# Will this change to a Trainium2 kernel pass its check?

The kernel runs 3 model parts in a row (ditxl, bertb, codegen350) on the 8 cores of one Trainium2 chip. It is written with Tile and Bass and kept as a source tree under src/, which a build step joins into one file. The check builds it, runs it in the instruction-level simulator with the race detector on, and compares the outputs with a reference. The source before the change passes.

## The change

~~~diff
--- a/src/bertb/config.py
+++ b/src/bertb/config.py
@@ -8,6 +8,6 @@
     return rank if rank < 6 else rank - 6
 B_V, B_O, G_A, B_A, B_DOWN, G_M, B_M, B_Q, B_K = 0, 6, 12, 18, 24, 30, 36, 42, 44
 C_GA, C_BA, C_UP, C_DOWN, ROWS = 46, 54, 62, 66, 74
-BROWS, WQKV, WO = 20, 22, 25
-WUP, WDN = (26, 27, 28, 29), (30, 31, 32, 36)
+BROWS, WQKV, WO = 18, 20, 23
+WUP, WDN = (26, 28, 29, 30), (31, 32, 33, 35)
 
--- a/src/codegen350/config.py
+++ b/src/codegen350/config.py
@@ -5,5 +5,5 @@
 EPS = 1e-5
 PIECE = 24
 GROUP = 8
-KEYS, WO, WQKV, VALUES, WUP, WDN = (35, 37, 33, 34), 38, 39, (42, 43, 44, 45), 46, 47
+KEYS, WO, WQKV, VALUES, WUP, WDN = (27, 34, 24, 25), 39, 36, (42, 43, 44, 45), 40, 41
 
--- a/src/codegen350/plan.py
+++ b/src/codegen350/plan.py
@@ -17,8 +17,9 @@
     return run(
         at,
         ("c_ya", [128, 8, XC, 48], BF, "boproj", "cqkv"), *((f"c_v{i}", CACHE, BF, "boproj", "cattn") for i in range(4)),
-        ("c_wqkv", [128, 3, KC, 128], BF, "boproj", "cqkv"),
     )
+def wqkv(at):
+    return run(at, ("c_wqkv", [128, 3, KC, 128], BF, "bup", "cqkv"))
 def wo(at):
     return run(at, ("c_wo", [128, D], BF, "boproj", "cout"))
 def weights(at):
--- a/src/common/sems.py
+++ b/src/common/sems.py
@@ -1,6 +1,6 @@
 from src.common.stream import NAMES as STREAM
 DITXL = (
-    "rows_m rows_1 rows_d co_pe co_dve md_pe md_act md_dve md_h md_ha x_m1 x_m2 sd_pe sd_dve sd_act x_st ln_nm ln_ev ln_evd ln_tp qk_pe qk_act qk_dve qv_pe qv_act qt_pe qt_act qt_dve own_pe own_dve "
+    "w_q w_v b1_pe b1_dve rows_m rows_1 rows_d co_pe co_dve md_pe md_act md_dve md_h md_ha x_m1 x_m2 sd_pe sd_dve sd_act x_st ln_nm ln_ev ln_evd ln_tp qk_pe qk_act qk_dve qv_pe qv_act qt_pe qt_act qt_dve own_pe own_dve "
     "x_mix0 x_mix1 op_pe op_dve op_act x_h2_00 x_h2_01 x_h2_02 x_h2_10 x_h2_11 x_h2_12 up_pe up_act dn_pe dn_dve "
     "x_ff_00 x_ff_01 x_ff_02 x_ff_10 x_ff_11 x_ff_12 rd_pe rd_dve "
     "ro_pe ro_act x_y0_0 x_y0_1"
@@ -11,5 +11,5 @@
 CODEGEN350 = (
     "rows_c cr_pe cr_dve ck_pe ck_act ck_dve x_hand_c cl_pe cl_dve cl_act cq_pe cq_dve cq_act cs_pe cs_dve cs_act cf_pe cf_act cf_dve x_part x_out"
 ).split()
-NAMES = ["su_pool", "su_fix", "hf_dve", "end", "sent", "sent_ff", "sent0", "own0", "sent1", "own1", "at_pe", "at_max", "at_row", "at_exp", "at_pv", "at_mix", *DITXL, *BERTB, *CODEGEN350, *STREAM]
+NAMES = ["su_pool", "su_fix", "end", "sent", "sent_ff", "sent0", "own0", "sent1", "own1", "at_pe", "at_max", "at_row", "at_exp", "at_pv", "at_mix", *DITXL, *BERTB, *CODEGEN350, *STREAM]
 
--- a/src/ditxl/columns.py
+++ b/src/ditxl/columns.py
@@ -1,6 +1,14 @@
 from src.common.kernel import ALU, BF
 from src.ditxl import config as c
 from src.ditxl.load import ROW_DMAS
+def first_biases(k, bank):
+    t, s = k.t, k.s
+    k.pe.wait_ge(s.rows_1, 16)
+    ps = k.bank(bank, dt=BF)[:, : c.M1]
+    k.pe.transpose(ps, t.d_rows1[:], t.ident[: c.M1, : c.M1]).then_inc(s.b1_pe, 1)
+    k.dve.wait_ge(s.b1_pe, 1)
+    k.dve.tensor_scalar(t.d_b1[:, 9:18], ps[:, 9:18], 1.0, None, ALU.add)
+    k.dve.tensor_copy(t.d_b1[:, 0:9], ps[:, 0:9]).then_inc(s.b1_dve, 1)
 def columns(k, bank):
     t, s = k.t, k.s
     k.pe.wait_ge(s.rows_d, 16 * ROW_DMAS)
--- a/src/ditxl/config.py
+++ b/src/ditxl/config.py
@@ -11,5 +11,5 @@
 AUG = 96
 M1, M2 = 18, 36
 B_MOD, B_O, B_DOWN, B_V, B_UP, B_Q, B_K, ROWS = 0, 36, 45, 54, 63, 68, 70, 72
-XO, WM1, X, WQ, WK, WV, WM2, WO, WUP, WDN, LOADS = 0, 2, 4, 10, 11, 12, 13, 15, 17, 18, 20
+XO, WM1, X, WK, WM2, WO, WUP, WDN, LOADS = 0, 2, 4, 10, 11, 13, 15, 16, 18
 
--- a/src/ditxl/heads.py
+++ b/src/ditxl/heads.py
@@ -1,25 +1,35 @@
 from src.common import attn
 from src.ditxl import config as c
-from src.ditxl import mod, qkv
+from src.ditxl import columns, mod, qkv
 def heads(k):
     t = k.t
     zero = dict(pe=0, max=0, row=0, exp=0, pv=0, mix=0)
     return attn.Heads(c.NT, c.E, c.AUG, c.SCALE, (0, 2, 6), (4, 5), (t.d_qT0, t.d_qT1), (t.d_kT0, t.d_kT1), t.d_vA, t.d_pT, t.d_nmax, t.d_rec, t.d_mix, zero)
 def run(k):
     a, s, pe = heads(k), k.s, k.pe
+    tile = lambda i: (attn.s_tile(k, a, 0, i), attn.maximum(k, a, 0, i))
+    bank = a.o_banks[1]
     qkv.tokens(k)
+    columns.columns(k, 4)
+    columns.second_biases(k)
+    qkv.turn(k, 0)
+    pe.wait_ge(s.co_dve, 1)
     qkv.v(k, 0)
-    qkv.turn(k, 0)
+    pe.wait_ge(s.qt_act, 1)
+    pe.wait_ge(s.qt_dve, 1)
+    tile(0)
+    qkv.turn(k, 1)
     qkv.v(k, 1)
-    qkv.turn(k, 1)
-    pe.wait_ge(s.qt_act, 1)
-    for i in range(c.NT):
-        if i < 3:
-            pe.wait_ge((s.qt_dve, s.qt_act, s.qt_dve)[i], (1, 2, 2)[i])
-        attn.s_tile(k, a, 0, i), attn.maximum(k, a, 0, i)
+    pe.wait_ge(s.qt_act, 2)
+    tile(1)
+    pe.wait_ge(s.qt_dve, 2)
+    tile(2)
     pe.wait_ge(s.qv_act, 2)
-    bank = a.o_banks[1]
-    attn.second_half(k, a, [
-        lambda: mod.second_sums(k, bank, 0, 18), lambda: mod.second_sums(k, bank, 18, 36), lambda: mod.second_rest(k, bank),
-        lambda: None, lambda: mod.second_rows(k, bank)])
+    mod.second_sums(k, bank)
+    tile(3)
+    mod.second_rest(k, bank)
+    tile(4)
+    mod.second_rows(k, bank)
+    tile(5)
+    attn.second_half(k, a)
 
--- a/src/ditxl/ln1.py
+++ b/src/ditxl/ln1.py
@@ -16,9 +16,9 @@
     if j >= 2:
         pe.wait_ge(s.ln_ev, j - 1)
         pe.wait_ge(s.ln_evd, j - 1)
-    slot, xh = k.bank(3 * (j % 2), 3), t.d_xh[:, j % 3, :].rearrange("n (p f) -> n p f", f=c.KC)
+    slot, xh = k.bank(3 * (j % 2), 3), t.d_xh[:, j % 3, :]
     for f in range(c.KC):
-        last = pe.matmul(slot[:, 128 * f : 128 * f + 128], xh[:, :, f], t.ident[:], start=True, stop=True)
+        last = pe.matmul(slot[:, 128 * f : 128 * f + 128], xh[:, 128 * f : 128 * f + 128], t.ident[:], start=True, stop=True)
     last.then_inc(s.ln_tp, 1)
 def empty(k, j):
     t, s, act, dve = k.t, k.s, k.act, k.dve
--- a/src/ditxl/load.py
+++ b/src/ditxl/load.py
@@ -1,11 +1,14 @@
 from src.common.stream import issue, issue_by_rank
 from src.ditxl import config as c
-def early_rows(k):
+def early(k):
     t, act, g = k.t, k.act, lambda n: k.ins["ditxl_" + n]
+    kp = lambda w: w.rearrange("(k p) n -> p k n", p=128)
     act.wait_ge(k.s.su_pool, 1)
     act.dma_start(t.d_cond[0:1, :], g("cond")[:, 0:128]).then_inc(k.s.rows_m, 16)
     act.dma_start(t.d_cond[1:2, :16], g("cond")[:, 128:144]).then_inc(k.s.rows_m, 16)
-    act.dma_start(t.d_bm1[:], g("b_mod")[0 : 2 * c.D].rearrange("(m p k) -> p m k", m=2, k=c.KC)).then_inc(k.s.rows_1, 16)
+    act.dma_start(t.d_rows1[:], g("b_mod")[0 : 2 * c.D].rearrange("(n p) -> n p", p=128)).then_inc(k.s.rows_1, 16)
+    act.dma_start(t.d_wqkv[:, 0], kp(g("w_q"))).then_inc(k.s.w_q, 16)
+    k.pool.dma_start(t.d_wqkv[:, 2], kp(g("w_v"))).then_inc(k.s.w_v, 16)
 def rows(k):
     t, sp, g = k.t, k.sp, lambda n: k.ins["ditxl_" + n]
     sp.wait_ge(k.s.su_pool, 2)
@@ -27,7 +30,7 @@
     issue_by_rank(k, c.XO, 2, lambda r: [(t.d_xo[c.L * h : c.L * (h + 1), :], xr[r, h]) for h in range(2)])
     issue(k, c.WM1, [(t.d_wm1[:], wm[0:128, :one]), (t.d_wm1b[:], wm[128:144, :one])])
     issue(k, c.X, [(t.d_x[:, j, :], x[:, j, :]) for j in range(c.NT)])
-    issue(k, c.WQ, [(t.d_wqkv[:, i], g("w_" + n).rearrange("(p k) n -> p k n", k=c.KC)) for i, n in enumerate("qkv")])
+    issue(k, c.WK, [(t.d_wqkv[:, 1], g("w_k").rearrange("(k p) n -> p k n", p=128))])
 def second(k):
     t, g = k.t, lambda n: k.ins["ditxl_" + n]
     kp = lambda w: w.rearrange("(k p) n -> p k n", p=128)
--- a/src/ditxl/mod.py
+++ b/src/ditxl/mod.py
@@ -1,5 +1,5 @@
 from src.common import exchange
-from src.common.kernel import ACT, ALU, AX, BF
+from src.common.kernel import ACT, ALU, BF
 from src.common.setup import IDENT
 from src.common.stream import RING
 from src.ditxl import config as c
@@ -18,16 +18,12 @@
     k.dve.wait_ge(s.md_dve, 2)
     k.dve.wait_ge(s.md_act, 1)
     k.dve.scalar_tensor_tensor(t.d_silu[:], t.d_th[:], 1.0, t.d_half[:], ALU.add, ALU.mult).then_inc(s.md_dve, 1)
-def sender_sums(k):
-    k.dve.wait_ge(k.s.su_pool, IDENT + 1)
-    for m in range(2):
-        k.dve.reduce_sum(k.t.half16[:, m : m + 1], k.t.ident_f[:16, 8 * m : 8 * m + 8], axis=AX.X).then_inc(k.s.hf_dve, 1)
-def sums(k, ps, w, blocks, load, first):
+def sums(k, ps, w, blocks, load):
     t, s, pe = k.t, k.s, k.pe
     pe.wait_ge(k.ring[load % RING], 16 * (load // RING + 1))
     pe.wait_ge(s.md_dve, 3)
     for b in blocks:
-        pe.matmul(ps[:, b : b + 1], w[:, 128 * b : 128 * b + 128], t.d_silu[:, 0:1], start=first and b == blocks[0], stop=False, skip_group_check=True)
+        pe.matmul(ps[:, b : b + 1], w[:, 128 * b : 128 * b + 128], t.d_silu[:, 0:1], start=b == 0, stop=False, skip_group_check=True)
 def rest(k, ps, w, n, load, mine, pe_at):
     t, s, pe, dve = k.t, k.s, k.pe, k.dve
     pe.wait_ge(k.ring[load % RING], 16 * (load // RING + 1))
@@ -44,28 +40,27 @@
     dve.wait_ge(s.md_pe, pe_at + 2)
     dve.tensor_copy(out[:], ps[:n, :128]).then_inc(s.md_dve, 1)
     k.pool.wait_ge(s.md_dve, dve_at + 2)
+def total(k, bank, n, every, sem, dve_at):
+    t, s, pe = k.t, k.s, k.pe
+    pe.wait_ge(sem, exchange.RECV)
+    pe.wait_ge(s.md_dve, dve_at + 2)
+    for r in range(8):
+        last = pe.matmul(k.bank(bank)[:, :n], every[:, r, :], t.ident_f[:n, :n], start=r == 0, stop=r == 7)
+    last.then_inc(s.md_pe, 1)
 def first(k, bank):
-    t = k.t
-    ps = k.bank(bank)
-    sums(k, ps, t.d_wm1, range(c.M1), c.WM1, True)
+    t, ps = k.t, k.bank(bank)
+    sums(k, ps, t.d_wm1, range(c.M1), c.WM1)
     rest(k, ps, t.d_wm1b, c.M1, c.WM1 + 1, t.d_m1, 1)
     rows(k, ps, c.M1, t.d_m1, t.d_m1r, 1, 3)
-    exchange.gather(k, t.d_m1a[:].rearrange("q (f n) -> q f n", n=128), t.d_m1r[:], k.s.x_m1, "R (m f) n -> S (m R) f n", m=2)
+    exchange.gather(k, t.d_m1a[:], t.d_m1r[:], k.s.x_m1, "R b f -> S b R f")
 def first_total(k, bank):
-    t, s, pe, dve = k.t, k.s, k.pe, k.dve
-    pe.wait_ge(s.x_m1, exchange.RECV)
-    pe.wait_ge(s.md_dve, 5)
-    pe.wait_ge(s.hf_dve, 2)
-    ps = k.bank(bank)[:, : c.M1]
-    parts = t.d_m1a[:].rearrange("q (p j) -> q p j", j=c.KC)
-    for j in range(c.KC):
-        last = pe.matmul(ps[:, 2 * j : 2 * j + 2], parts[:, :, j], t.half16[:], start=True, stop=True)
-    last.then_inc(s.md_pe, 1)
-    v = ps.rearrange("p (j m) -> p j m", m=2)
+    t, s, dve = k.t, k.s, k.dve
+    total(k, bank, c.M1, t.d_m1a, s.x_m1, 3)
+    ps = k.bank(bank)
     dve.wait_ge(s.md_pe, 4)
-    dve.wait_ge(s.rows_1, 16)
-    dve.tensor_add(t.d_sh1[:], v[:, :, 0], t.d_bm1[:, 0, :]).then_inc(s.md_dve, 1)
-    dve.scalar_tensor_tensor(t.d_sc1[:], v[:, :, 1], 1.0, t.d_bm1[:, 1, :], ALU.add, ALU.add).then_inc(s.md_dve, 1)
+    dve.wait_ge(s.b1_dve, 1)
+    dve.tensor_add(t.d_sh1[:], ps[:, 0:9], t.d_b1[:, 0:9]).then_inc(s.md_dve, 1)
+    dve.tensor_add(t.d_sc1[:], ps[:, 9:18], t.d_b1[:, 9:18]).then_inc(s.md_dve, 1)
 def apply_first(k):
     t, s, dve, act = k.t, k.s, k.dve, k.act
     dve.wait_ge(s.md_dve, 7)
@@ -80,8 +75,8 @@
             act.activation(t.d_hT[:, j, :], t.d_xT[:, j, :], ACT.Identity, bias=sh, scale=sc).then_inc(s.md_ha, 1)
         else:
             dve.tensor_scalar(t.d_hT[:, j, :], t.d_xT[:, j, :], sc, sh, ALU.mult, ALU.add).then_inc(s.md_h, 1)
-def second_sums(k, bank, b0, b1):
-    sums(k, k.bank(bank), k.t.d_wm2, range(b0, b1), c.WM2, b0 == 0)
+def second_sums(k, bank):
+    sums(k, k.bank(bank), k.t.d_wm2, range(c.M2), c.WM2)
 def second_rest(k, bank):
     rest(k, k.bank(bank), k.t.d_wm2b, c.M2, c.WM2 + 1, k.t.d_m2, 4)
 def second_rows(k, bank):
@@ -89,12 +84,8 @@
     rows(k, k.bank(bank), c.M2, t.d_m2, t.d_m2r, 4, 7)
     exchange.gather(k, t.d_m2a[:], t.d_m2r[:], k.s.x_m2, "R b f -> S b R f")
 def second_total(k, bank):
-    t, s, pe, dve = k.t, k.s, k.pe, k.dve
-    pe.wait_ge(s.x_m2, exchange.RECV)
-    pe.wait_ge(s.md_dve, 9)
-    for r in range(8):
-        last = pe.matmul(k.bank(bank)[:, : c.M2], t.d_m2a[:, r, :], t.ident_f[: c.M2, : c.M2], start=r == 0, stop=r == 7)
-    last.then_inc(s.md_pe, 1)
+    t, s, dve = k.t, k.s, k.dve
+    total(k, bank, c.M2, t.d_m2a, s.x_m2, 7)
     b = t.d_cols
     dve.wait_ge(s.md_pe, 7)
     dve.wait_ge(s.co_dve, 3)
--- a/src/ditxl/plan.py
+++ b/src/ditxl/plan.py
@@ -7,7 +7,7 @@
     return run(
         at,
         ("d_rows", [ROWS, 128], BF, "load", "ln1"), ("d_cols", [128, ROWS], F32, "ln1", "nout"), ("d_bm", [128, M2], F32, "ln1", "attn"),
-        ("d_bm1", [128, 2, KC], BF, "load", "ln1"), ("d_cond", [2, 128], BF, "load", "ln1"), ("d_cc", [128, 2], F32, "ln1", "ln1"),
+        ("d_rows1", [M1, 128], BF, "load", "ln1"), ("d_b1", [128, M1], F32, "ln1", "ln1"), ("d_cond", [2, 128], BF, "load", "ln1"), ("d_cc", [128, 2], F32, "ln1", "ln1"),
         ("d_th", [128, 2], F32, "ln1", "ln1"), ("d_half", [128, 2], F32, "ln1", "ln1"), ("d_silu", [128, 2], BF, "ln1", "attn"),
         ("d_m1", [128, M1], F32, "ln1", "ln1"), ("d_m1r", [M1, 128], F32, "ln1", "ln1"),
         ("d_sh1", col, F32, "ln1", "qkv"), ("d_sc1", col, F32, "ln1", "qkv"),
@@ -39,7 +39,7 @@
         ("d_xb", ch, F32, "attn", f), ("d_mT", ch, BF, f, f), ("d_rb", ch, BF, f, f), ("d_c", ch, BF, f, f),
         ("d_sq", ch, BF, f, f), ("d_rstd", [128, 2, L], F32, f, f), ("d_t", ch, BF, f, f),
     )
-    blocks, _ = run(mid, ("d_m1a", [16, D], F32, "load", "ln1"), ("d_m2a", [M2, 8, 128], F32, "load", "attn"))
+    blocks, _ = run(mid, ("d_m1a", [M1, 8, 128], F32, "load", "ln1"), ("d_m2a", [M2, 8, 128], F32, "load", "attn"))
     last, end = run(
         mid,
         ("d_h2", ch, BF, f, "upn"), ("d_out", [L, 2, D], BF, "upn", "nout"), ("d_r", ch, F32, f, "nout"), ("d_y", ch, BF, "dnc", "boproj"),
--- a/src/ditxl/qkv.py
+++ b/src/ditxl/qkv.py
@@ -15,8 +15,8 @@
 FIXED = 7
 def tokens(k):
     t, s, pe = k.t, k.s, k.pe
-    for i in (c.WQ, c.WK):
-        pe.wait_ge(k.ring[i % RING], 16 * (i // RING + 1))
+    pe.wait_ge(s.w_q, 16)
+    pe.wait_ge(k.ring[c.WK % RING], 16 * (c.WK // RING + 1))
     for j in range(c.KC):
         pe.wait_ge((s.md_h, s.md_h, s.md_ha)[j % 3], (2 * (j // 3) + 1, 2 * (j // 3) + 2, j // 3 + 1)[j % 3])
         for n in range(c.NT):
@@ -31,7 +31,7 @@
 def v(k, u):
     t, s, pe, act = k.t, k.s, k.pe, k.act
     if u == 0:
-        pe.wait_ge(k.ring[c.WV % RING], 16 * (c.WV // RING + 1))
+        pe.wait_ge(s.w_v, 16)
         act.wait_ge(s.su_fix, FIXED)
     ps = k.bank(V_BANK[u])
     for i in range(3):
--- a/src/plan.py
+++ b/src/plan.py
@@ -7,7 +7,7 @@
 f, z = "load", "cout"
 CONST, at = run(
     0,
-    ("ident", [128, 128], BF, f, z), ("ones", [128, 128], BF, f, z), ("ident_f", [128, 128], F32, f, z), ("half16", [16, 2], F32, f, z), ("eps6", [128, 1], F32, f, z), ("eps5", [128, 1], F32, f, z),
+    ("ident", [128, 128], BF, f, z), ("ones", [128, 128], BF, f, z), ("ident_f", [128, 128], F32, f, z), ("eps6", [128, 1], F32, f, z), ("eps5", [128, 1], F32, f, z),
 )
 D_COLS, at = d.columns(at)
 B_COLS, at = b.columns(at)
@@ -27,15 +27,16 @@
 ROWS, FIRST_AT = d.rows(ROWS_AT)
 B_ACTS, acts_end = b.acts(ROWS_AT)
 B_FIRST, k2_at = b.first(FIRST_AT)
+C_WQKV, _ = c.wqkv(FIRST_AT)
 C_ACTS, c_acts_end = c.acts(FIRST_AT + 13824)
-K2, k3_at = c.key(k2_at, 2, "oproj")
-K3, end = c.key(k3_at, 3, "oproj")
+K2, k3_at = c.key(k2_at, 2, "load")
+K3, end = c.key(k3_at, 3, "load")
 PLAN = CONST + D_COLS + B_COLS + C_CONSTS + EARLY + D_FF + B_FF + C_VALUES + C_WEIGHTS + MIDDLE + B_OVER_WO + B_OVER_FF
-PLAN += C_WO + ROWS + B_ACTS + B_FIRST + C_ACTS + K0 + K1 + K2 + K3
+PLAN += C_WQKV + C_WO + ROWS + B_ACTS + B_FIRST + C_ACTS + K0 + K1 + K2 + K3
 FREE = END - BASE - end
 assert values_end <= b_ff_at and k0_end <= MIDDLE_AT and weights_end <= k0_at and over_wo_end <= ff_at and wo_end <= ROWS_AT
 assert c_acts_end <= k2_at and acts_end <= FIRST_AT, (c_acts_end - k2_at, acts_end - FIRST_AT)
 assert FREE >= 0, FREE
 BEFORE = ("c_row", "c_cs", "c_one", "c_csc", "c_swap")
-LAST = {n for n, *_ in C_CONSTS + C_VALUES + C_WEIGHTS + C_WO + C_ACTS + K0 + K1 + K2 + K3 if n not in BEFORE} | {"ident", "ones", "eps5", "b_cols"}
+LAST = {n for n, *_ in C_CONSTS + C_VALUES + C_WEIGHTS + C_WO + C_WQKV + C_ACTS + K0 + K1 + K2 + K3 if n not in BEFORE} | {"ident", "ones", "eps5", "b_cols"}
 
--- a/src/schedule.py
+++ b/src/schedule.py
@@ -14,23 +14,20 @@
 def start(k):
     k.act.preload_act_table_set("exp_and_others")
     setup.constants(k)
+    load.early(k)
     qkv.fixed(k)
-    load.early_rows(k)
-    mod.sender_sums(k)
     stats.own(k, 6)
     mod.silu(k, 7)
     k.act.preload_act_table_set("natural_log_exp_and_others")
+    columns.first_biases(k, 5)
     mod.first(k, 7)
-    columns.columns(k, 4)
-    columns.second_biases(k)
     stats.columns(k, 6)
     for j in range(7):
         if j < 6:
             ln1.scale(k, j), ln1.turn(k, j)
         if j:
             ln1.empty(k, j - 1)
-        if j == 2:
-            mod.first_total(k, 7)
+    mod.first_total(k, 7)
     mod.apply_first(k)
 def ditxl(k):
     heads.run(k)
--- a/src/stream_order.py
+++ b/src/stream_order.py
@@ -10,28 +10,27 @@
     b.rows(k)
     b.first(k)
     g.rows(k)
-    b.up(k, 0)
+    g.keys(k, 2), g.keys(k, 3)
     wait(s.x_mix0, RECV)
     wait(s.at_pv, 2)
+    b.up(k, 0), g.keys(k, 0)
+    wait(s.x_h2_02, RECV)
     b.up(k, 1), b.up(k, 2)
-    wait(s.x_h2_02, RECV)
-    b.up(k, 3), b.down(k, 0)
     wait(s.x_hand1, RECV)
     wait(s.op_pe, 10)
-    b.down(k, 1), b.down(k, 2), g.keys(k, 2), g.keys(k, 3), g.keys(k, 0)
+    b.up(k, 3), b.down(k, 0), b.down(k, 1), b.down(k, 2)
     wait(s.x_bmix, RECV)
     wait(s.up_pe, 10)
     wait(s.dn_pe, 18)
-    b.down(k, 3)
-    g.keys(k, 1), g.out(k)
+    g.keys(k, 1), b.down(k, 3)
+    wait(s.bo_pe, 3)
+    g.qkv(k), g.out(k)
+    wait(s.bu_pe, 3)
+    g.ff(k)
     wait(s.rd_pe, 6)
     wait(s.sent_ff, 96)
-    g.qkv(k)
     g.values(k, 0), g.values(k, 1)
 def in_codegen(k):
-    s, wait = k.s, k.sp.wait_ge
-    wait(s.x_hand_c, RECV)
+    k.sp.wait_ge(k.s.x_hand_c, RECV)
     g.values(k, 2), g.values(k, 3)
-    wait(s.bu_pe, 3)
-    g.ff(k)
 
~~~

## Review

Nothing has been printed yet. The diff moves the loads, the ring numbers and the codegen tiles around in the memory plan, so the start is the plan hunk: at which offsets do the tiles c_wqkv, K2, K3 and the ditxl rows lie, and what lifetimes do they have as neighbours?

~~~text
$ cat -n src/plan.py | sed -n '1,60p'
1	from concourse import mybir
2	from src.common.arena import BASE, END, run
3	from src.bertb import plan as b
4	from src.codegen350 import plan as c
5	from src.ditxl import plan as d
6	BF, F32 = mybir.dt.bfloat16, mybir.dt.float32
7	f, z = "load", "cout"
8	CONST, at = run(
9	    0,
10	    ("ident", [128, 128], BF, f, z), ("ones", [128, 128], BF, f, z), ("ident_f", [128, 128], F32, f, z), ("half16", [16, 2], F32, f, z), ("eps6", [128, 1], F32, f, z), ("eps5", [128, 1], F32, f, z),
11	)
12	D_COLS, at = d.columns(at)
13	B_COLS, at = b.columns(at)
14	C_CONSTS, EARLY_AT = c.consts(at)
15	EARLY, MIDDLE_AT = d.early(EARLY_AT)
16	D_FF, b_ff_at = d.ff(EARLY_AT)
17	B_FF, k0_at = b.ff(b_ff_at)
18	K0, k0_end = c.key(k0_at, 0, "oproj")
19	C_VALUES, values_end = c.values(EARLY_AT)
20	C_WEIGHTS, weights_end = c.weights(b_ff_at)
21	MIDDLE, ROWS_AT = d.middle(MIDDLE_AT)
22	ff_at = MIDDLE_AT + 20736
23	B_OVER_WO, over_wo_end = b.over_wo(MIDDLE_AT)
24	B_OVER_FF, k1_at = b.over_ff(ff_at)
25	K1, wo_at = c.key(k1_at, 1, "boproj")
26	C_WO, wo_end = c.wo(wo_at)
27	ROWS, FIRST_AT = d.rows(ROWS_AT)
28	B_ACTS, acts_end = b.acts(ROWS_AT)
29	B_FIRST, k2_at = b.first(FIRST_AT)
30	C_ACTS, c_acts_end = c.acts(FIRST_AT + 13824)
31	K2, k3_at = c.key(k2_at, 2, "oproj")
32	K3, end = c.key(k3_at, 3, "oproj")
33	PLAN = CONST + D_COLS + B_COLS + C_CONSTS + EARLY + D_FF + B_FF + C_VALUES + C_WEIGHTS + MIDDLE + B_OVER_WO + B_OVER_FF
34	PLAN += C_WO + ROWS + B_ACTS + B_FIRST + C_ACTS + K0 + K1 + K2 + K3
35	FREE = END - BASE - end
36	assert values_end <= b_ff_at and k0_end <= MIDDLE_AT and weights_end <= k0_at and over_wo_end <= ff_at and wo_end <= ROWS_AT
37	assert c_acts_end <= k2_at and acts_end <= FIRST_AT, (c_acts_end - k2_at, acts_end - FIRST_AT)
38	assert FREE >= 0, FREE
39	BEFORE = ("c_row", "c_cs", "c_one", "c_csc", "c_swap")
40	LAST = {n for n, *_ in C_CONSTS + C_VALUES + C_WEIGHTS + C_WO + C_ACTS + K0 + K1 + K2 + K3 if n not in BEFORE} | {"ident", "ones", "eps5", "b_cols"}
~~~

The lines show K2 and K3 after the BERT first tiles, and C_ACTS at FIRST_AT + 13824; sizes and lifetimes of the ditxl side are not in them. Following d.early, d.middle, d.rows from there: which ditxl tiles lie in EARLY, MIDDLE and ROWS, and in which phases do they live?

~~~text
$ cat -n src/ditxl/plan.py | sed -n '1,60p'
1	from concourse import mybir
2	from src.common.arena import run
3	from src.ditxl.config import D, E, KC, L, M1, M2, NT, ROWS, T
4	BF, F32 = mybir.dt.bfloat16, mybir.dt.float32
5	def columns(at):
6	    col = [128, KC]
7	    return run(
8	        at,
9	        ("d_rows", [ROWS, 128], BF, "load", "ln1"), ("d_cols", [128, ROWS], F32, "ln1", "nout"), ("d_bm", [128, M2], F32, "ln1", "attn"),
10	        ("d_bm1", [128, 2, KC], BF, "load", "ln1"), ("d_cond", [2, 128], BF, "load", "ln1"), ("d_cc", [128, 2], F32, "ln1", "ln1"),
11	        ("d_th", [128, 2], F32, "ln1", "ln1"), ("d_half", [128, 2], F32, "ln1", "ln1"), ("d_silu", [128, 2], BF, "ln1", "attn"),
12	        ("d_m1", [128, M1], F32, "ln1", "ln1"), ("d_m1r", [M1, 128], F32, "ln1", "ln1"),
13	        ("d_sh1", col, F32, "ln1", "qkv"), ("d_sc1", col, F32, "ln1", "qkv"),
14	        ("d_m2", [128, M2], F32, "qkv", "attn"), ("d_m2r", [M2, 128], F32, "qkv", "attn"),
15	        ("d_mod", [128, 4, KC], F32, "attn", "nout"), ("d_mbo", col, F32, "attn", "oproj"), ("d_mbd", col, F32, "attn", "nout"),
16	        ("d_st", [2 * L, 3, 6], F32, "ln1", "ln1"), ("d_mv", [2 * L, 2], F32, "ln1", "ln1"), ("d_sr", [2, 2 * L], F32, "ln1", "ln1"),
17	        ("d_sra", [2, 2, 8, L], F32, "load", "ln1"), ("d_mc", [128, NT, 2], F32, "ln1", "ln1"), ("d_rs", [128, NT], F32, "ln1", "ln1"),
18	        ("d_nmax", [128, 2 * NT], BF, "attn", "attn"), ("d_rec", [128, NT, 1], F32, "attn", "attn"),
19	    )
20	def early(at):
21	    x, at = run(at, ("d_x", [128, NT, D], BF, "load", "ln1"), ("d_xh", [128, 3, D], BF, "ln1", "ln1"))
22	    p, _ = run(x[0][3], ("d_pT", [128, 2, NT, T], BF, "attn", "attn"))
23	    qk, _ = run(x[0][3], ("d_qk", [128, NT, 288], BF, "qkv", "qkv"))
24	    xt, at = run(at, ("d_xT", [128, KC, T], BF, "ln1", "ln1"), ("d_wm1", [128, 128 * M1], BF, "load", "ln1"), ("d_wm1b", [16, 128 * M1], BF, "load", "ln1"))
25	    w, _ = run(xt[0][3], ("d_wm2", [128, 128 * M2], BF, "qkv", "attn"), ("d_wm2b", [16, 128 * M2], BF, "qkv", "attn"))
26	    rest, at = run(
27	        at,
28	        ("d_hT", [128, KC, T], BF, "ln1", "qkv"), ("d_wqkv", [128, 3, KC, 144], BF, "load", "qkv"),
29	        *((f"d_{n}T{h}", [128, T], BF, "load", "attn") for n in "qk" for h in range(2)), ("d_vA", [128, NT, 2, E + 1], BF, "load", "attn"),
30	    )
31	    return x + p + qk + xt + w + rest, at
32	def middle(at):
33	    return run(at, ("d_wo", [128, KC, D], BF, "load", "oproj"), ("d_wup", [128, KC, 576], BF, "load", "battn"), ("d_wdn", [128, 5, D], BF, "load", "nout"))
34	def rows(at):
35	    ch, f = [128, 2, KC, L], "oproj"
36	    first, mid = run(
37	        at,
38	        ("d_mix", [128, NT, 144], BF, "attn", "attn"), ("d_mr", [L, 2, 8, 144], BF, "load", f), ("d_xo", [2 * L, D], BF, "load", f),
39	        ("d_xb", ch, F32, "attn", f), ("d_mT", ch, BF, f, f), ("d_rb", ch, BF, f, f), ("d_c", ch, BF, f, f),
40	        ("d_sq", ch, BF, f, f), ("d_rstd", [128, 2, L], F32, f, f), ("d_t", ch, BF, f, f),
41	    )
42	    blocks, _ = run(mid, ("d_m1a", [16, D], F32, "load", "ln1"), ("d_m2a", [M2, 8, 128], F32, "load", "attn"))
43	    last, end = run(
44	        mid,
45	        ("d_h2", ch, BF, f, "upn"), ("d_out", [L, 2, D], BF, "upn", "nout"), ("d_r", ch, F32, f, "nout"), ("d_y", ch, BF, "dnc", "boproj"),
46	    )
47	    return first + blocks + last, end
48	def ff(at):
49	    return run(
50	        at,
51	        ("d_h2a", [128, 2, 8, KC, L], BF, "oproj", "battn"), ("d_hid", [128, 5, 384], BF, "upc", "dnn"),
52	        ("d_part", [128, 8, KC, L], BF, "dnc", "nout"), ("d_pr", [128, 2, 8, KC, L], BF, "oproj", "nout"),
53	    )
~~~

The plan lines leave the sequence of phases and the sizes of the BERT and CodeGen regions unseen. This look asks which run tuples src/bertb/plan.py holds, in order to place c_wqkv and the keys against b_first and b_acts by offset.

~~~text
$ grep -rnE . src/bertb/plan.py
1:from concourse import mybir
2:from src.common.arena import run
3:from src.bertb.config import D, E, FF, HC, KC, L, NT, ROWS, T
4:BF, F32 = mybir.dt.bfloat16, mybir.dt.float32
5:def columns(at):
6:    return run(at, ("b_rows", [ROWS, 128], BF, "load", "qkv"), ("b_cols", [128, ROWS], F32, "qkv", "cout"), ("b_up", [HC, 128], BF, "load", "bup"))
7:UP, DN = [128, KC, 768], [128, 6, D]
8:def first(at):
9:    return run(
10:        at,
11:        ("b_wqkv", [128, 3, KC, 128], BF, "load", "bqkv"), ("b_wo", [128, KC, D], BF, "load", "boproj"), ("b_pT", [128, 2, NT, T], BF, "battn", "battn"),
12:        ("b_wup0", UP, BF, "load", "bup"), ("b_wup1", UP, BF, "load", "bup"),
13:    )
14:def ff(at):
15:    return run(at, ("b_wup2", UP, BF, "oproj", "bup"), ("b_wup3", UP, BF, "oproj", "bup"), ("b_wdn0", DN, BF, "oproj", "bdn"))
16:def over_wo(at):
17:    return run(at, ("b_wdn1", DN, BF, "upc", "bdn"), ("b_wdn2", DN, BF, "upc", "bdn"), ("b_out", [L, D], BF, "bout", "bout"))
18:def over_ff(at):
19:    return run(at, ("b_wdn3", DN, BF, "boproj", "bdn"), ("b_hid", [128, HC, L], BF, "bup", "bdn"), ("b_x1b", [128, KC, L], F32, "boproj", "bdn"))
20:def acts(at):
21:    ch = [128, KC, L]
22:    return run(
23:        at,
24:        ("b_xa", [128, 8, KC, L], BF, "upc", "bqkv"),
25:        *((f"b_{n}{h}", [128, T], BF, "upc", "battn") for n in ("qT", "kT") for h in range(2)),
26:        ("b_vT", [128, T], BF, "bqkv", "bqkv"), ("b_vA", [128, NT, 2, E + 1], BF, "upc", "battn"),
27:        ("b_nmax", [128, 2 * NT], BF, "battn", "battn"), ("b_rec", [128, NT, 1], F32, "battn", "battn"),
28:        ("b_mix", [128, NT, 128], BF, "battn", "battn"), ("b_mr", [L, 8, 128], BF, "upc", "boproj"), ("b_mT", ch, BF, "boproj", "boproj"),
29:        ("b_xb", ch, F32, "bqkv", "boproj"), ("b_r", ch, F32, "boproj", "bdn"), ("b_rb", ch, BF, "boproj", "bdn"), ("b_c", ch, BF, "boproj", "bdn"),
30:        ("b_sq", ch, BF, "boproj", "bdn"), ("b_rstd", [128, L], F32, "boproj", "bdn"), ("b_t", ch, BF, "boproj", "bdn"),
31:        ("b_x1", ch, BF, "boproj", "bdn"), ("b_y", ch, BF, "bdn", "bout"),
32:    )
~~~

Both sides read: K2 and K3 lie beyond the BERT first tiles, and c_wqkv at FIRST_AT shares b_wqkv, which lives until bqkv, and b_wo, which lives until boproj. Neither shows the queue order. The stream_order hunk moves issues: what surrounds it before the change, and which waits now stand ahead of keys 0 and c_wqkv?

~~~text
$ cat -n src/stream_order.py | sed -n '1,45p'
1	from src.bertb import load as b
2	from src.codegen350 import load as g
3	from src.common.exchange import RECV
4	from src.ditxl import load as d
5	def before_codegen(k):
6	    s, wait = k.s, k.sp.wait_ge
7	    d.first(k)
8	    d.rows(k)
9	    d.second(k)
10	    b.rows(k)
11	    b.first(k)
12	    g.rows(k)
13	    b.up(k, 0)
14	    wait(s.x_mix0, RECV)
15	    wait(s.at_pv, 2)
16	    b.up(k, 1), b.up(k, 2)
17	    wait(s.x_h2_02, RECV)
18	    b.up(k, 3), b.down(k, 0)
19	    wait(s.x_hand1, RECV)
20	    wait(s.op_pe, 10)
21	    b.down(k, 1), b.down(k, 2), g.keys(k, 2), g.keys(k, 3), g.keys(k, 0)
22	    wait(s.x_bmix, RECV)
23	    wait(s.up_pe, 10)
24	    wait(s.dn_pe, 18)
25	    b.down(k, 3)
26	    g.keys(k, 1), g.out(k)
27	    wait(s.rd_pe, 6)
28	    wait(s.sent_ff, 96)
29	    g.qkv(k)
30	    g.values(k, 0), g.values(k, 1)
31	def in_codegen(k):
32	    s, wait = k.s, k.sp.wait_ge
33	    wait(s.x_hand_c, RECV)
34	    g.values(k, 2), g.values(k, 3)
35	    wait(s.bu_pe, 3)
36	    g.ff(k)
~~~

Ring numbers changed in the three configs. Starting from the names issue and issue_by_rank in the load hunk: how does each load number map to a semaphore and target, which number goes with which call, and does an issue wait for the earlier load of its slot?

~~~text
$ grep -rnE 'RING|issue|def |NAMES|kp\(|rows_|rearrange\(|assert|range\(|dma_start' src/common/stream.py
1:RING = 10
2:NAMES = [f"stream{i}" for i in range(RING)]
3:def issue(k, first, loads):
5:        if i >= RING:
6:            k.sp.wait_ge(k.ring[i % RING], 16 * (i // RING))
7:        k.sp.dma_start(dst, src).then_inc(k.ring[i % RING], 16)
8:def issue_by_rank(k, first, count, loads_of):
9:    for i in range(first, first + count):
10:        if i >= RING:
11:            k.sp.wait_ge(k.ring[i % RING], 16 * (i // RING))
14:            k.sp.dma_start(dst, src).then_inc(k.ring[i % RING], 16)
~~~

The same question of numbers needs the issuing side. Which load numbers, tiles and counts does every issue call in src pass, together with the dimensions of the configs?

~~~text
$ grep -rnE 'issue\(k|issue_by_rank\(k|^[A-Z][A-Z0-9_, ]+ = [^{]*[0-9]+' src
src/ditxl/down.py:5:BANKS = ((0, 4, 5), (1, 2, 3))
src/ditxl/down.py:6:SUM_BANKS = ((0, 4, 5), (1, 2, 3))
src/ditxl/config.py:1:D, T, E, FF = 1152, 768, 72, 4608
src/ditxl/config.py:2:KC = 9
src/ditxl/config.py:3:NT = 6
src/ditxl/config.py:4:SCALE = 0.11785113
src/ditxl/config.py:5:EPS = 1e-6
src/ditxl/config.py:6:HID = 576
src/ditxl/config.py:7:CHUNKS = [128, 128, 128, 128, 64]
src/ditxl/config.py:9:HALVES = (1, 0)
src/ditxl/config.py:10:PIECES = 3
src/ditxl/config.py:11:AUG = 96
src/ditxl/config.py:12:M1, M2 = 18, 36
src/ditxl/config.py:13:B_MOD, B_O, B_DOWN, B_V, B_UP, B_Q, B_K, ROWS = 0, 36, 45, 54, 63, 68, 70, 72
src/ditxl/config.py:14:XO, WM1, X, WQ, WK, WV, WM2, WO, WUP, WDN, LOADS = 0, 2, 4, 10, 11, 12, 13, 15, 17, 18, 20
src/ditxl/plan.py:4:BF, F32 = mybir.dt.bfloat16, mybir.dt.float32
src/ditxl/up.py:5:BANKS = (1, 2, 3, 6, 7)
src/ditxl/load.py:22:ROW_DMAS = 8
src/ditxl/load.py:27:    issue_by_rank(k, c.XO, 2, lambda r: [(t.d_xo[c.L * h : c.L * (h + 1), :], xr[r, h]) for h in range(2)])
src/ditxl/load.py:28:    issue(k, c.WM1, [(t.d_wm1[:], wm[0:128, :one]), (t.d_wm1b[:], wm[128:144, :one])])
src/ditxl/load.py:29:    issue(k, c.X, [(t.d_x[:, j, :], x[:, j, :]) for j in range(c.NT)])
src/ditxl/load.py:30:    issue(k, c.WQ, [(t.d_wqkv[:, i], g("w_" + n).rearrange("(p k) n -> p k n", k=c.KC)) for i, n in enumerate("qkv")])
src/ditxl/load.py:37:    issue(k, c.WM2, [(t.d_wm2[:], wm[0:128, one:]), (t.d_wm2b[:], wm[128:144, one:])])
src/ditxl/load.py:39:    issue(k, c.WO, [(t.d_wo[:, :5, :], wo[:, :5, :]), (t.d_wo[:, 5:, :], wo[:, 5:, :]), (t.d_wup[:], kp(g("w_up"))),
src/ditxl/qkv.py:4:TILE_BANK = (6, 7, 0, 1, 2, 3)
src/ditxl/qkv.py:5:V_BANK = (4, 5)
src/ditxl/qkv.py:6:TURN_BANK = ((6, 0), (2, 6))
src/ditxl/qkv.py:15:FIXED = 7
src/ditxl/out.py:4:BANKS = ((0, 4), (1, 2))
src/ditxl/oproj.py:6:PE, DVE, ACT = 6, 15, 6
src/ditxl/oproj.py:7:TURN = (0, 4)
src/ditxl/oproj.py:8:GROUP = ((1, 2, 3), (5, 0, 4))
src/ditxl/oproj.py:9:STATS = ((6, 7), (5, 0))
src/schedule.py:13:BF = mybir.dt.bfloat16
src/common/arena.py:3:BASE, END = 16512, 229344
src/common/arena.py:4:BANK = 512
src/common/arena.py:5:BANKS = 8
src/common/arena.py:6:PHASES = ["load", "ln1", "qkv", "attn", "oproj", "upc", "dnc", "upn", "bqkv", "battn", "dnn", "nout", "boproj", "bup", "bdn", "bout", "cqkv", "cattn", "cout"]
src/common/stream.py:1:RING = 10
src/common/stream.py:3:def issue(k, first, loads):
(91 lines in all)
~~~

The ring numbers follow the new issue order and RING is 10, the slots being reused only after a wait. Keys 0 now starts after x_mix0 and at_pv 2, while d_qT0 to d_vA end the EARLY run. In src/common/attn.py, what do at_pv 2 and x_mix0 stand for, and which reads of q, k and v come after them?

~~~text
$ grep -rnE . src/common/attn.py
1:from src.common.kernel import ACT, ALU, AX
2:class Heads:
3:    def __init__(self, n, e, aug, scale, slots, o_banks, qT, kT, vA, pT, nmax, rec, mix, base):
4:        self.n, self.e, self.aug, self.scale, self.slots, self.o_banks = n, e, aug, scale, slots, o_banks
5:        self.qT, self.kT, self.vA, self.pT, self.nmax, self.rec, self.mix = qT, kT, vA, pT, nmax, rec, mix
6:        self.b = base
7:def slot(k, a, r):
8:    return k.bank(a.slots[r % 3], 2 if a.n > 4 else 1)
9:def spans(a):
10:    return [(x, min(512, 128 * a.n - x)) for x in range(0, 128 * a.n, 512)]
11:def s_tile(k, a, h, i):
12:    s, pe, n, b = k.s, k.pe, a.n, a.b
13:    if h == 0 and i >= 3:
14:        pe.wait_ge(s.at_max, b["max"] + i - 2)
15:    elif h == 1 and i == 0:
16:        pe.wait_ge(s.at_max, b["max"] + n - 1)
17:    elif h == 1 and i == 1:
18:        pe.wait_ge(s.at_row, b["row"] + 1)
19:    elif h == 1:
20:        pe.wait_ge(s.at_exp, b["exp"] + i - 1)
21:    r = i if h == 0 else n + 1 + 2 * i
22:    ps = slot(k, a, r)
23:    for x, w in spans(a):
24:        last = pe.matmul(ps[:, x : x + w], a.qT[h][:, 128 * i : 128 * i + 128], a.kT[h][:, x : x + w], start=True, stop=True)
25:    last.then_inc(s.at_pe, 1)
26:def maximum(k, a, h, i):
27:    s, dve, n = k.s, k.dve, a.n
28:    r = i if h == 0 else n + 1 + 2 * i
29:    dve.wait_ge(s.at_pe, a.b["pe"] + r + 1)
30:    dve.reduce_max(a.nmax[:, h * n + i : h * n + i + 1], slot(k, a, r)[:, : 128 * n], axis=AX.X, negate=True).then_inc(s.at_max, 1)
31:def row(k, a, h):
32:    s, pe, n, b = k.s, k.pe, a.n, a.b
33:    r = n if h == 0 else 3 * n + 1
34:    pe.wait_ge(s.at_max, b["max"] + n * (h + 1))
35:    if h == 1:
36:        pe.wait_ge(s.at_exp, b["exp"] + n - 1)
37:    ps = slot(k, a, r)
38:    for i in range(n):
39:        last = pe.matmul(ps[a.aug : a.aug + 1, 128 * i : 128 * i + 128], a.nmax[:, h * n + i : h * n + i + 1], k.t.ident[:], start=True, stop=True)
40:    last.then_inc(s.at_pe, 1)
(110 lines in all)
~~~

K0 starts at k0_at, so its end and the c_wup, c_wdn and c_wqkv sizes matter. What do the run tuples of the CodeGen plan place, and in which function does each lie?

~~~text
$ grep -rnE . src/codegen350/plan.py
1:from concourse import mybir
2:from src.common.arena import run
3:from src.codegen350.config import B, D, E, KC, PIECE, XC
4:BF, F32 = mybir.dt.bfloat16, mybir.dt.float32
5:CACHE = [128, PIECE, 2, E]
6:def consts(at):
7:    f, z = "load", "cout"
8:    return run(
9:        at,
10:        ("c_rot", [128, 128], BF, f, z), ("c_swap", [128, 64, 2], BF, f, z), ("c_row", [1, 2, 128], F32, f, z), ("c_cs", [1, 2, 16], BF, f, z),
11:        ("c_one", [1, 1], F32, f, z), ("c_csc", [128, 2], F32, f, z), ("c_hones", [128, 128], BF, f, z), ("c_hrow", [1, 2, 128], BF, f, z),
12:        ("c_first", [128, 1], F32, f, z), ("c_fr", [1, B], BF, f, z), ("c_bdn", [1, D], BF, f, z),
13:    )
14:def key(at, i, first):
15:    return run(at, (f"c_k{i}", CACHE, BF, first, "cattn"))
16:def values(at):
17:    return run(
18:        at,
19:        ("c_ya", [128, 8, XC, 48], BF, "boproj", "cqkv"), *((f"c_v{i}", CACHE, BF, "boproj", "cattn") for i in range(4)),
20:        ("c_wqkv", [128, 3, KC, 128], BF, "boproj", "cqkv"),
21:    )
22:def wo(at):
23:    return run(at, ("c_wo", [128, D], BF, "boproj", "cout"))
24:def weights(at):
25:    return run(at, ("c_wup", [128, KC, 512], BF, "bdn", "cattn"), ("c_wdn", [128, 4, D], BF, "bdn", "cout"))
26:def acts(at):
27:    f, x, h = "bdn", [128, XC, B], [128, B]
28:    return run(
29:        at,
30:        ("c_x", x, BF, "bout", "cout"), ("c_c", x, BF, "cqkv", "cqkv"), ("c_sq", x, BF, "cqkv", "cqkv"), ("c_rstd", h, F32, "cqkv", "cqkv"),
31:        ("c_t", x, BF, "cqkv", "cqkv"), ("c_hT", [128, KC, B], BF, "cqkv", "cattn"),
32:        ("c_q", h, BF, "cqkv", "cattn"), ("c_k", h, BF, "cqkv", "cattn"), ("c_v", h, BF, "cqkv", "cattn"), ("c_qbd", [128, B, 2], BF, f, "cattn"),
33:        ("c_z", h, BF, "cqkv", "cattn"), ("c_sb", [128, 2, B], BF, "cattn", "cattn"), ("c_nm", [B, 2], F32, "cattn", "cattn"),
34:        ("c_nmax", [B, 2], BF, "cattn", "cattn"), ("c_mrow", [1, 2, B], BF, "cattn", "cattn"), ("c_p", [128, 2, B], BF, "cattn", "cattn"),
35:        ("c_ps", h, F32, "cattn", "cattn"), ("c_dd", h, F32, "cattn", "cattn"), ("c_u", h, F32, "cattn", "cattn"), ("c_mix", h, BF, "cattn", "cout"),
36:        ("c_hid", [128, 4, B], BF, "cattn", "cout"), ("c_xm", x, BF, "cqkv", "cout"), ("c_part", [B, D], BF, "cout", "cout"),
37:        ("c_pr", [B, 8, 128], BF, "cqkv", "cout"), ("c_blk", [B, 128], BF, "cout", "cout"), ("c_y", [B, 8, 128], BF, "cqkv", "cout"),
38:    )
~~~

attn.py shows the s_tile counts, and row, but lines 41 on, with at_pv and second_half, remain open; plan.py shows the keys last until cattn. The heads hunk reorders turn and v and adds the columns calls: which engines read d_cols in tokens, turn and v, and after which waits?

~~~text
$ cat -n src/ditxl/qkv.py | sed -n '4,65p'
4	TILE_BANK = (6, 7, 0, 1, 2, 3)
5	V_BANK = (4, 5)
6	TURN_BANK = ((6, 0), (2, 6))
7	def fixed(k):
8	    t, s, pool = k.t, k.s, k.pool
9	    todo = [(t.d_vA[:, :, :, c.E : c.E + 1], 1.0)] + [(v[64:128, :], 0.0) for v in (t.d_qT0, t.d_kT0, t.d_qT1, t.d_kT1)]
10	    todo += [(v[c.AUG : c.AUG + 1, :], 1.0) for v in (t.d_kT0, t.d_kT1)]
11	    pool.wait_ge(s.su_pool, 9)
12	    for i, (out, value) in enumerate(todo):
13	        pool.wait_ge(s.su_fix, i)
14	        pool.memset(out, value).then_inc(s.su_fix, 1)
15	FIXED = 7
16	def tokens(k):
17	    t, s, pe = k.t, k.s, k.pe
18	    for i in (c.WQ, c.WK):
19	        pe.wait_ge(k.ring[i % RING], 16 * (i // RING + 1))
20	    for j in range(c.KC):
21	        pe.wait_ge((s.md_h, s.md_h, s.md_ha)[j % 3], (2 * (j // 3) + 1, 2 * (j // 3) + 2, j // 3 + 1)[j % 3])
22	        for n in range(c.NT):
23	            last = pe.matmul(k.bank(TILE_BANK[n])[:, :288], t.d_hT[:, j, 128 * n : 128 * n + 128], t.d_wqkv[:, 0:2, j, :], start=j == 0, stop=j == c.KC - 1)
24	            if j == c.KC - 1:
25	                last.then_inc(s.qk_pe, 1)
26	    for n in range(c.NT):
27	        engine, done = ((k.act, s.qk_act), (k.dve, s.qk_dve))[n % 2]
28	        engine.wait_ge(s.qk_pe, n + 1)
29	        src = k.bank(TILE_BANK[n])[:, :288]
30	        (engine.copy(t.d_qk[:, n, :], src) if engine is k.act else engine.tensor_copy(t.d_qk[:, n, :], src)).then_inc(done, 1)
31	def v(k, u):
32	    t, s, pe, act = k.t, k.s, k.pe, k.act
33	    if u == 0:
34	        pe.wait_ge(k.ring[c.WV % RING], 16 * (c.WV // RING + 1))
35	        act.wait_ge(s.su_fix, FIXED)
36	    ps = k.bank(V_BANK[u])
37	    for i in range(3):
38	        for j in range(c.KC):
39	            n = 128 * (3 * u + i)
40	            last = pe.matmul(ps[:, 144 * i : 144 * i + 144], t.d_hT[:, j, n : n + 128], t.d_wqkv[:, 2, j, :], start=j == 0, stop=j == c.KC - 1)
41	    last.then_inc(s.qv_pe, 1)
42	    act.wait_ge(s.qv_pe, u + 1)
43	    act.copy(t.d_vA[:, 3 * u : 3 * u + 3, :, : c.E], ps[:, :432].rearrange("p (i h e) -> p i h e", i=3, h=2)).then_inc(s.qv_act, 1)
44	def turn(k, h):
45	    t, s, pe, act, dve = k.t, k.s, k.pe, k.act, k.dve
46	    pe.wait_ge(s.qk_act, 3)
47	    pe.wait_ge(s.qk_dve, 3)
48	    if h == 1:
49	        pe.wait_ge(s.qt_act, 1)
50	    for i in range(2):
51	        ps = k.bank(TURN_BANK[h][i], 2)
52	        for n in range(c.NT):
53	            at = 144 * i + c.E * h
54	            last = pe.matmul(ps[: c.E, 128 * n : 128 * n + 128], t.d_qk[:, n, at : at + c.E], t.ident[:], start=True, stop=True)
55	        last.then_inc(s.qt_pe, 1)
56	    q, kk = (t.d_qT0, t.d_qT1)[h], (t.d_kT0, t.d_kT1)[h]
57	    col = lambda at: t.d_cols[: c.E, at + h : at + h + 1]
58	    act.wait_ge(s.qt_pe, 2 * h + 1)
59	    act.activation(q[: c.E, :], k.bank(TURN_BANK[h][0], 2)[: c.E, : c.T], ACT.Identity, bias=col(c.B_Q)).then_inc(s.qt_act, 1)
60	    if h == 0:
61	        dve.wait_ge(s.su_fix, FIXED)
62	    dve.wait_ge(s.qt_pe, 2 * h + 2)
63	    dve.tensor_scalar(kk[: c.E, :], k.bank(TURN_BANK[h][1], 2)[: c.E, : c.T], col(c.B_K), None, ALU.add).then_inc(s.qt_dve, 1)
~~~

d_cols is read in qkv.turn: by act for B_Q at line 59 after qt_pe 1, by dve for B_K; the other d_cols reads are not in v. The su_fix wait of act stands in v(0), now behind turn(0). In columns.columns, who writes d_cols, which inc follows, and does act wait there?

~~~text
$ cat -n src/ditxl/columns.py | sed -n '1,30p'
1	from src.common.kernel import ALU, BF
2	from src.ditxl import config as c
3	from src.ditxl.load import ROW_DMAS
4	def columns(k, bank):
5	    t, s = k.t, k.s
6	    k.pe.wait_ge(s.rows_d, 16 * ROW_DMAS)
7	    ps = k.bank(bank, dt=BF)[:, : c.ROWS]
8	    k.pe.transpose(ps, t.d_rows[:], t.ident[: c.ROWS, : c.ROWS]).then_inc(s.co_pe, 1)
9	    k.dve.wait_ge(s.co_pe, 1)
10	    k.dve.tensor_copy(t.d_cols[:], ps).then_inc(s.co_dve, 1)
11	def second_biases(k):
12	    t, s = k.t, k.s
13	    k.dve.wait_ge(s.co_dve, 1)
14	    k.dve.tensor_copy(t.d_bm[:], t.d_cols[:, 0:36]).then_inc(s.co_dve, 1)
15	    k.dve.wait_ge(s.co_dve, 2)
16	    k.dve.tensor_scalar(t.d_bm[:, 18:27], t.d_cols[:, 18:27], 1.0, None, ALU.add).then_inc(s.co_dve, 1)
~~~

columns writes d_cols on dve at line 10 with co_dve 1, and neither of its functions makes act wait. The keys hazard from plan.py and attn.py is still open: where do at_pv and the second-half reads of kT and vA stand in the rest of attn.py?

~~~text
$ cat -n src/common/attn.py | sed -n '41,110p'
41	def empty_row(k, a, h, engine):
42	    n = a.n
43	    r = n if h == 0 else 3 * n + 1
44	    engine.wait_ge(k.s.at_pe, a.b["pe"] + r + 1)
45	    out, ps = a.qT[h][a.aug : a.aug + 1, :], slot(k, a, r)[a.aug : a.aug + 1, : 128 * n]
46	    (engine.copy(out, ps) if engine is k.act else engine.tensor_copy(out, ps)).then_inc(k.s.at_row, 1)
47	def t_tile(k, a, h, i):
48	    s, pe, n, b = k.s, k.pe, a.n, a.b
49	    if i == 0:
50	        pe.wait_ge(s.at_row, b["row"] + h + 1)
51	    if h == 0:
52	        pe.wait_ge(s.at_max, b["max"] + n + i)
53	    elif i == 1:
54	        pe.wait_ge(s.at_exp, b["exp"] + n)
55	    elif i >= 3:
56	        pe.wait_ge(s.at_exp, b["exp"] + n + i - 2)
57	    r = n + 2 + 2 * i if h == 0 else 3 * n + 2 + i
58	    ps = slot(k, a, r)
59	    for x, w in spans(a):
60	        last = pe.matmul(ps[:, x : x + w], a.kT[h][:, 128 * i : 128 * i + 128], a.qT[h][:, x : x + w], start=True, stop=True)
61	    last.then_inc(s.at_pe, 1)
62	def exp(k, a, h, i):
63	    s, act, n = k.s, k.act, a.n
64	    r = n + 2 + 2 * i if h == 0 else 3 * n + 2 + i
65	    act.wait_ge(s.at_pe, a.b["pe"] + r + 1)
66	    act.activation(a.pT[:, h, i, :], slot(k, a, r)[:, : 128 * n], ACT.Exp, scale=a.scale).then_inc(s.at_exp, 1)
67	def pv(k, a, h, i):
68	    s, pe, n = k.s, k.pe, a.n
69	    pe.wait_ge(s.at_exp, a.b["exp"] + h * n + i + 1)
70	    w = a.e + 1
71	    o = k.bank(a.o_banks[h])
72	    for j in range(n):
73	        last = pe.matmul(o[:, w * j : w * j + w], a.pT[:, h, i, 128 * j : 128 * j + 128], a.vA[:, i, h, :w], start=i == 0 and j == 0, stop=i == n - 1, skip_group_check=True)
74	    if i == n - 1:
75	        last.then_inc(s.at_pv, 1)
76	def finish(k, a, h):
77	    s, dve, n, w = k.s, k.dve, a.n, a.e + 1
78	    o = k.bank(a.o_banks[h])[:, : n * w].rearrange("p (j w) -> p j w", w=w)
79	    dve.wait_ge(s.at_pv, a.b["pv"] + h + 1)
80	    if h == 1:
81	        dve.wait_ge(s.at_mix, a.b["mix"] + 2)
82	    dve.reciprocal(a.rec[:], o[:, :, a.e : a.e + 1]).then_inc(s.at_mix, 1)
83	    dve.wait_ge(s.at_mix, a.b["mix"] + 2 * h + 1)
84	    dve.tensor_mul(a.mix[:, :, a.e * h : a.e * h + a.e], o[:, :, : a.e], a.rec[:].to_broadcast([128, n, a.e])).then_inc(s.at_mix, 1)
85	def second_half(k, a, fill=()):
86	    n, fill = a.n, iter(fill)
87	    more = lambda: next(fill, lambda: None)()
88	    row(k, a, 0)
89	    empty_row(k, a, 0, k.act)
90	    for i in range(n):
91	        s_tile(k, a, 1, i)
92	        maximum(k, a, 1, i)
93	        more()
94	        t_tile(k, a, 0, i)
95	        exp(k, a, 0, i)
96	        more()
97	        if i:
98	            pv(k, a, 0, i - 1)
99	    row(k, a, 1)
100	    empty_row(k, a, 1, k.dve)
101	    pv(k, a, 0, n - 1)
102	    finish(k, a, 0)
103	    for i in range(n):
104	        t_tile(k, a, 1, i)
105	        exp(k, a, 1, i)
106	        more()
107	        if i:
108	            pv(k, a, 1, i - 1)
109	    pv(k, a, 1, n - 1)
110	    finish(k, a, 1)
~~~

Line 75 puts at_pv 2 on the last PV matmul of head 1, and lines 60 and 73 put the kT, qT and vA reads ahead of it on pe, so keys 0 is covered against them. Still open are c_wqkv, ff and d_cols. Where does all of src name co_dve, bo_pe or bu_pe?

~~~text
$ grep -rnE 'co_dve|bo_pe|bu_pe' src
src/ditxl/columns.py:10:    k.dve.tensor_copy(t.d_cols[:], ps).then_inc(s.co_dve, 1)
src/ditxl/columns.py:13:    k.dve.wait_ge(s.co_dve, 1)
src/ditxl/columns.py:14:    k.dve.tensor_copy(t.d_bm[:], t.d_cols[:, 0:36]).then_inc(s.co_dve, 1)
src/ditxl/columns.py:15:    k.dve.wait_ge(s.co_dve, 2)
src/ditxl/columns.py:16:    k.dve.tensor_scalar(t.d_bm[:, 18:27], t.d_cols[:, 18:27], 1.0, None, ALU.add).then_inc(s.co_dve, 1)
src/ditxl/mod.py:100:    dve.wait_ge(s.co_dve, 3)
src/common/sems.py:3:    "rows_m rows_1 rows_d co_pe co_dve md_pe md_act md_dve md_h md_ha x_m1 x_m2 sd_pe sd_dve sd_act x_st ln_nm ln_ev ln_evd ln_tp qk_pe qk_act qk_dve qv_pe qv_act qt_pe qt_act qt_dve own_pe own_dve "
src/common/sems.py:9:    "rows_b rows_u bc_pe bc_dve bf_dve x_hand0 x_hand1 bq_pe bq_act bq_dve x_bmix bo_pe bo_dve bo_act bu_pe bu_act bd_pe bd_dve bd_act br_pe br_act x_y1_0"
src/stream_order.py:35:    wait(s.bu_pe, 3)
src/bertb/ff.py:27:        last.then_inc(s.bu_pe, 1)
src/bertb/ff.py:28:        act.wait_ge(s.bu_pe, q + 1)
src/bertb/oproj.py:21:    last.then_inc(s.bo_pe, 1)
src/bertb/oproj.py:22:    dve.wait_ge(s.bo_pe, 1)
src/bertb/oproj.py:32:        last.then_inc(s.bo_pe, 1)
src/bertb/oproj.py:33:        dve.wait_ge(s.bo_pe, 2 + g)
src/bertb/oproj.py:38:    m = Norm(t.b_r[:], t.b_rb[:], t.b_c[:], t.b_sq[:], t.b_rstd[:], t.b_t[:], t.eps5[:], c.D, STATS, (s.bo_pe, s.bo_dve, s.bo_act), {"pe": 3, "dve": 2, "act": 0})
src/codegen350/qkv.py:12:    k.dve.wait_ge(k.s.bu_pe, 3)
~~~

The grep over src gives the complete list for co_dve: columns.py lines 13 and 15 and mod.py line 100 wait on it, each on dve, and the change adds only the pe wait after turn(0). bo_pe 3 is the second group inc at oproj.py line 32 if g runs 0 and 1; bu_pe 3 stays unread at its loop. Does the unguarded act read of d_cols decide the check?

## Verdict

1. The change renumbers loads, loads keys earlier, moves c_wqkv, stores features block by block, and moves columns.columns from start to just after qkv.tokens. 2. Main hazard: columns.py:10 writes d_cols on dve (co_dve 1); qkv.py:59 reads its B_Q column on act after qt_pe 1. Formerly the write preceded the ln1 calls and tokens on dve, and qk_dve 3 (qkv.py:47) likely carried that order through pe to act. Now the dve copies of tokens (lines 26-30) come before the write, so qk_dve 3 does not cover it. The new pe wait for co_dve 1 stands behind turn(0), after qt_pe 1; the grep shows no act wait on co_dve. The dve read at line 63 follows the write on its own engine, behind the dve wait for co_dve 1 (columns.py:13). This fires. 3. act's su_fix wait (line 35) now follows turn(0), whose write of rows 0-71 meets the memset of rows 64-127; the exchanges likely order it, but this is open. 4. Keys 0 over d_qT to d_vA: at_pv 2 (attn.py:75) follows their reads on pe; closed. K2 and K3 lie beyond b_first (plan.py:29-32); closed. 5. Ring numbers match the issue order; closed. 6. c_wqkv lies over b_wqkv and b_wo; bo_pe 3 is likely the last b_wo group (oproj.py:32). c_wup and c_wdn over b_ff need bu_pe 3, whose loop is unread; open. 7. Bank 5 and ident in first_biases: ln1 and setup unread; open.

Forecast: data race.

## The check

~~~text
tile_stack_ditxl_bertb_codegen350.py: 42 modules, 1696 lines
E   concourse.bass_interp.WorkerRaceCondition: Worker process crashed during simulation: 1 (exit code 1), 2 (exit code 1), 3 (exit code 1), 4 (exit code 1), 5 (exit code 1), 6 (exit code 1), 7 (exit code 1), 8 (exit code 1)
E   Worker 1 raised bass_rust.RaceCondition: Single-core race (core 0)
E   READ(timed_kernel/d_cols_100) without proper synchronization with prior op WRITE(timed_kernel/d_cols_100) which is DVE instruction #37, but this READ is only synchronized with DVE instructions through #36.
E   Prior Instruction I-1874 : DVE TensorCopy wait:S[co_pe]>=1 out=[dt.float32@timed_kernel/d_cols_100_set:[[72, 128], [1, 72]]] in=[dt.bfloat16@banks_set+4096:[[8192, 128], [1, 72]]]  update:S[co_dve]++1 layer=timed_kernel
E   Current Instruction I-1894 : ACT Activation wait:S[qt_pe]>=1 out=[dt.bfloat16@timed_kernel/d_qT0_151_set:[[768, 72], [1, 768]]] in=[dt.float32@banks_set+3072:[[4096, 72], [1, 768]], dt.float32@timed_kernel/d_cols_100_set+68:[[72, 72], [1, 1]], 1, 0] func=ActivationFunctionType.Identity  update:S[qt_act]++1 layer=timed_kernel
E   Prior WRITE AP: PhysicalAccessPattern(ap=[[72, 128], [1, 72]], offset=0, dtype=dt.float32, dynamic_ap_info=None, memref='timed_kernel/d_cols_100', memsetref='timed_kernel/d_cols_100_set', shape_register=None, bass_ap=None)
E   Current READ AP: PhysicalAccessPattern(ap=[[72, 72], [1, 1]], offset=68, dtype=dt.float32, dynamic_ap_info=None, memref='timed_kernel/d_cols_100', memsetref='timed_kernel/d_cols_100_set', shape_register=None, bass_ap=None)
E   Shadow view of prior WRITE:364
E   Shadow view of current READ:399
E   Prior Instruction Traceback:
E     File "test_sim_stack_ditxl_bertb_codegen350.py", line 1161, in test_tile_stack_ditxl_bertb_codegen350
E       _rtest()
E     File "test_sim_stack_ditxl_bertb_codegen350.py", line 867, in test_tile_stack_ditxl_bertb_codegen350
E       _ret = tile_stack_ditxl_bertb_codegen350_kernel(tc, ins, outs)
E     File "src/main.py:27, in tile_stack_ditxl_bertb_codegen350_kernel
E       schedule__program(k)
E     File "src/schedule.py:104, in schedule__program
E       schedule__ditxl(k)
E     File "src/schedule.py:33, in schedule__ditxl
E       ditxl_heads__run(k)
E     File "src/ditxl/heads.py:13, in ditxl_heads__run
E       ditxl_columns__columns(k, 4)
E     File "src/ditxl/columns.py:18, in ditxl_columns__columns
E       k.dve.tensor_copy(t.d_cols[:], ps).then_inc(s.co_dve, 1)
E   Current Instruction Traceback:
E     File "test_sim_stack_ditxl_bertb_codegen350.py", line 1161, in test_tile_stack_ditxl_bertb_codegen350
E       _rtest()
E     File "test_sim_stack_ditxl_bertb_codegen350.py", line 867, in test_tile_stack_ditxl_bertb_codegen350
E       _ret = tile_stack_ditxl_bertb_codegen350_kernel(tc, ins, outs)
E     File "src/main.py:27, in tile_stack_ditxl_bertb_codegen350_kernel
E       schedule__program(k)
E     File "src/schedule.py:104, in schedule__program
E       schedule__ditxl(k)
E     File "src/schedule.py:33, in schedule__ditxl
E       ditxl_heads__run(k)
E     File "src/ditxl/heads.py:15, in ditxl_heads__run
E       ditxl_qkv__turn(k, 0)
E     File "src/ditxl/qkv.py:59, in ditxl_qkv__turn
E       act.activation(q[: ditxl_config__E, :], k.bank(ditxl_qkv__TURN_BANK[h][0], 2)[: ditxl_config__E, : ditxl_config__T], common_kernel__ACT.Identity, bias=col(ditxl_config__B_Q)).then_inc(s.qt_act, 1)
E   caused by RuntimeError: in instruction I-1894: OpDebugInfo(OpDebugInfoData { op_name: None, tensorizer_id: None, filename: Some("tile_stack_ditxl_bertb_codegen350.py"), lineno: Some(1331), bass_funcname: Some("ditxl_qkv__turn"), kernel_name: Some("test_tile_stack_ditxl_bertb_codegen350:timed_kernel"), 
E   (The other workers' errors are in this exception's `raised`, and on stderr.)
1 failed
~~~

## Finding the cause

The check failed as the verdict said: a RaceCondition on d_cols between the DVE copy at columns.py:18 and the act activation at qkv.py:59, ordered through DVE instruction 36 while the copy is 37. In the changed heads.py named by the traceback, where exactly does the pe wait for co_dve stand relative to turn(0) and v(0)?

~~~text
$ cat -n src/ditxl/heads.py | sed -n '8,35p'
8	def run(k):
9	    a, s, pe = heads(k), k.s, k.pe
10	    tile = lambda i: (attn.s_tile(k, a, 0, i), attn.maximum(k, a, 0, i))
11	    bank = a.o_banks[1]
12	    qkv.tokens(k)
13	    columns.columns(k, 4)
14	    columns.second_biases(k)
15	    qkv.turn(k, 0)
16	    pe.wait_ge(s.co_dve, 1)
17	    qkv.v(k, 0)
18	    pe.wait_ge(s.qt_act, 1)
19	    pe.wait_ge(s.qt_dve, 1)
20	    tile(0)
21	    qkv.turn(k, 1)
22	    qkv.v(k, 1)
23	    pe.wait_ge(s.qt_act, 2)
24	    tile(1)
25	    pe.wait_ge(s.qt_dve, 2)
26	    tile(2)
27	    pe.wait_ge(s.qv_act, 2)
28	    mod.second_sums(k, bank)
29	    tile(3)
30	    mod.second_rest(k, bank)
31	    tile(4)
32	    mod.second_rows(k, bank)
33	    tile(5)
34	    attn.second_half(k, a)
~~~

heads.py line 16 has the pe wait for co_dve 1, one line behind qkv.turn(k, 0) at line 15, so qt_pe 1 can be raised before the DVE copy into d_cols has finished. Does placing the wait ahead of turn(0) give the act read its order, and what does the check report next, the open points included?

The message names the act activation of turn(0) (qkv.py:59), which reads d_cols for the query bias after qt_pe 1, and the DVE copy into d_cols (columns.py:18, DVE instruction 37). The read is ordered only through instruction 36. The change moved columns.columns from start to heads.py:13, after qkv.tokens. The dve copies of tokens, which pe meets through qk_dve 3 at the head of turn, therefore come before the d_cols copy. Pe raises qt_pe 1 without having waited for co_dve: the wait the change added stands at heads.py:16, after turn(0) and ahead of v(0), too late for qt_pe 1. No act wait names co_dve. With that wait ahead of turn(0), qt_pe 1 carries the copy to act, and v(0) still follows the wait.

~~~diff
--- a/src/ditxl/heads.py
+++ b/src/ditxl/heads.py
@@ -12,8 +12,8 @@
     qkv.tokens(k)
     columns.columns(k, 4)
     columns.second_biases(k)
+    pe.wait_ge(s.co_dve, 1)
     qkv.turn(k, 0)
-    pe.wait_ge(s.co_dve, 1)
     qkv.v(k, 0)
     pe.wait_ge(s.qt_act, 1)
     pe.wait_ge(s.qt_dve, 1)
~~~

The race on d_cols goes away, since act reads after qt_pe 1 and pe raises that after co_dve 1. The check likely passes; the likeliest remaining failure is a race of the act write of d_qT0 with its memset, or of c_wup with the last BERT up projection.

~~~text
tile_stack_ditxl_bertb_codegen350.py: 42 modules, 1696 lines
Relative error of output 0 in the simulator: 2.491e-03
Relative error of output 1 in the simulator: 5.698e-03
Relative error of output 2 in the simulator: 7.312e-03
1 passed
~~~

The fix was run again with one part left out at a time (lines of the changed kernel):
- src/ditxl/heads.py:15: needed; without it: E   concourse.bass_interp.WorkerRaceCondition: Worker process crashed during simulation: 1 (exit code 1), 2 (exit code 1), 3 (exit code 1), 4 (exit code 1), 5 (exit code 1), 6 (exit code 1), 7 (exit c
- src/ditxl/heads.py:16: not needed, the check passes without it.

What is left of the fix, which passes:

~~~diff
--- a/src/ditxl/heads.py
+++ b/src/ditxl/heads.py
@@ -12,6 +12,7 @@
     qkv.tokens(k)
     columns.columns(k, 4)
     columns.second_biases(k)
+    pe.wait_ge(s.co_dve, 1)
     qkv.turn(k, 0)
     pe.wait_ge(s.co_dve, 1)
     qkv.v(k, 0)
~~~

## Why

In the changed kernel, heads.py calls columns.columns after qkv.tokens, so the DVE copy into d_cols follows the token copies that raise qk_dve. In turn(0), pe waits for qk_dve 3 and raises qt_pe, after which act reads d_cols; the added pe wait for co_dve 1 stood behind turn(0). The check reported a RaceCondition: the copy was DVE instruction 37, the read ordered only through 36. With that wait ahead of turn(0) the check passed, with or without the later one; without it, the run failed with a WorkerRaceCondition.

The act read of d_cols held where pe, before raising qt_pe, had waited for a dve increment made by the d_cols copy or by a later dve instruction, and failed where the awaited dve increments all came before that copy.

Read before the verdict: src/plan.py:1-60, src/ditxl/plan.py:1-60, src/stream_order.py:1-45, src/ditxl/qkv.py:4-65, src/ditxl/columns.py:1-30, src/common/attn.py:41-110.
